# Will this change to a Trainium2 kernel pass its check?

The kernel runs 3 model parts in a row (internlm, longf, tinymoe) on the 8 cores of one Trainium2 chip. It is written with Tile and Bass and kept as a source tree under src/, which a build step joins into one file. The check builds it, runs it in the instruction-level simulator with the race detector on, and compares the outputs with a reference. The source before the change passes.

## The change

~~~diff
--- a/src/common/pe.py
+++ b/src/common/pe.py
@@ -9,4 +9,7 @@
         nc.tensor.transpose(out[: prod(block.shape[1:]), n, :], block, ident[: block.shape[0], : block.shape[0]])
 def cut(ap, width=P):
     return [ap[:, at : at + width] for at in range(0, ap.shape[-1], width)]
+def keep_warm(nc, out, rows, count):
+    for _ in range(count):
+        nc.tensor.matmul(out, lhsT=rows[:, 0:P], rhs=rows, start=True, stop=True)
 
--- a/src/common/program.py
+++ b/src/common/program.py
@@ -21,6 +21,7 @@
         self.scores = Banks(self.arena, [4, 5])
         self.sums = Banks(self.arena, [6, 7])
         self.lifts = Banks(self.arena, [2, 3, 4, 5])
+        self.lone = Banks(self.arena, [0])
     def area(self, start=CONSTANTS_END, end=END):
         return Area(self.arena, start, end)
 
--- a/src/longf/own.py
+++ b/src/longf/own.py
@@ -9,7 +9,7 @@
     gain, bias = (plan.norms[:, NORMS.index(f"{x}_{which}"), :] for x in "gb")
     layer_norm_pairs(k.nc, out[:], plan.sum[:], gain, bias, EPS, plan.scratch.take(), plan.wide[:], k.consts.half[:])
 def project(k, plan):
-    out = k.sums.take("out2", [P, HALF], F32)
+    out = k.lifts.take("out2", [P, HALF], F32)
     pairs = [(k.consts.row(ROW_O, ROWS, OWN), plan.rows[:]), *((plan.mix_all[:, r, :], plan.w_o[:, r, :]) for r in range(WORKERS))]
     for n, (lhsT, w) in enumerate(pairs):
         for h in range(2):
@@ -18,16 +18,16 @@
     norm(k, plan, plan.mid, out[:], plan.x_own, "a")
     k.nc.vector.tensor_single_scalar(plan.eighth[:], plan.biases[:, HIDDEN_STEPS:], 1.0 / CORES, ALU.mult)
 def gather_mid(k, link, plan):
-    bank = k.flips.take("flip", [P, BLOCKS, P], BF16)
+    bank = k.lone.take("flip", [P, BLOCKS, P], BF16)
     flip(k.nc, bank, cut(plan.mid[:]), k.consts.ident)
     copy(k.nc, "dve", plan.midT[:].rearrange("p (h b) t -> p b h t", h=2), bank[:].rearrange("p b (h t) -> p b h t", h=2))
     link.gather(plan.midT_all[:], plan.midT[:], "R p s t -> S p R s t")
 def lift(k, plan, f):
-    bank = k.scores.take("hidden2", [P, TOKENS], F32)
+    bank = k.lifts.take("hidden2", [P, TOKENS], F32)
     chain(k.nc, bank[:], [(plan.w_up[:, s, f * P : (f + 1) * P], plan.midT_all[:, :, s, :]) for s in range(STEPS)])
     k.nc.scalar.activation(plan.hidden[:, f, :], bank[:], FN.Gelu_apprx_tanh, bias=plan.biases[:, f : f + 1])
 def lower(k, plan, s):
-    bank = k.scores.take("down2", [P, TOKENS], F32)
+    bank = k.lifts.take("down2", [P, TOKENS], F32)
     chain(k.nc, bank[:], [(plan.w_down[:, f, s * P : (s + 1) * P], plan.hidden[:, f, :]) for f in range(HIDDEN_STEPS)])
     sums, bias = bank[:].rearrange("p (r t) -> p r t", t=OWN), plan.eighth[:, s : s + 1]
     if s % 2:
@@ -38,7 +38,7 @@
     link.scatter(plan.parts[:], plan.part[:].rearrange("p r s t -> p r (s t)"), "R p S c -> S p R c")
 def finish(k, link, plan):
     add_parts(k.nc, plan.total[:].rearrange("p s t -> p (s t)"), plan.parts[:])
-    bank = k.flips.take("flip", [P, BLOCKS, P], BF16)
+    bank = k.lone.take("flip", [P, BLOCKS, P], BF16)
     for s in range(STEPS):
         h, b = divmod(s, BLOCKS)
         k.nc.tensor.transpose(bank[h * OWN : (h + 1) * OWN, b, :], plan.total[:, s, :], k.consts.ident[:])
--- a/src/schedule.py
+++ b/src/schedule.py
@@ -2,7 +2,9 @@
 from contextlib import ExitStack
 from src import score
 from src.common.exchange import exchange
+from src.common.pe import keep_warm
 from src.common.program import Program
+from src.common.types import F32, P
 from src.internlm import attention as attention1
 from src.internlm import loads as loads1
 from src.internlm import output as output1
@@ -93,6 +95,7 @@
         return {
             "x": lambda n: k.marks.mark(n),
             "C": lambda: k.consts.late(),
+            "y": lambda n: keep_warm(k.nc, k.flips.take("warm", [P, 512], F32)[:], p.w_o[:, 0, 0:512], 2 * n),
             "N": lambda: near.constants(k, p),
             "g": lambda n: near.spread_norm(k, p, n),
             "X": flip_tokens,
--- a/src/score.py
+++ b/src/score.py
@@ -1,21 +1,21 @@
 INTERNLM = """
 R0 F0 G0 R1 I G1 b r E0 J00 J01 F1 J02 J03
-q J10 J11 K0 J12 S0 J13 F2 T0 R2 E1
-J20 V0 J21 K1 J22 S1 J23 F3 T1 R3 C
-J30 V1 J31 K2 J32 S2 J33 F4 T2 R4
-J40 V2 J41 K3 J42 S3 J43 O1 T3
-V3 K4 g0 g1 S4 O2 O3 T4 V4 N
+q J10 J11 K0 J12 S0 J13 F2 R2
+J20 T0 J21 K1 V0 J22 S1 J23 F3 R3 C
+J30 T1 J31 K2 V1 J32 S2 J33 F4 R4
+J40 T2 J41 K3 V2 J42 S3 J43 O1 T3
+K4 V3 g0 g1 S4 O2 O3 T4 V4 N
 """
 CROSSING = """
-O0 X0 P0 H0 X1 P1 H1 O4 Q0 w0
+O0 X0 P0 H0 X1 P1 H1 O4 Q0 w0 y3
 """
 LONGF = """
-X2 x1 Y0@1 U1@1 P2 H2 a0 g2 g3 n0 M B a1 a2 t0 v0
-n1 x2 Y1@2 E2@2 w1 t1 v1
-n2 n3 n4 n5 Q1 X3 P3 H3 w2 w3 t2 v2 t3 v3 W o0
-n6 o1 U2 U3 Y2 U4 U0
+X2 x1 E1@1 P2 H2 a0 g2 g3 n0 M B a1 a2 t0 v0 X3 P3 H3 y2
+n1 x2 U1@2 U2@2 U3@2 Y0@2 Y1@2 w1 y4
+n2 n3 t1 n4 v1 n5 Q1 w2 t2 v2 y2
+n6 E2 U4 U0 w3 y8
 """
 TINYMOE = """
-m0 m1 L0 m2 A0 o2 L1 D0 A1 E3 Y3 u0 u1 u2 d0 d1 d2 d3 d4 d5 o3 D1 L2 A2 o4 E4 Y4 D2 L3 Q2 A3 L4 D3 A4 D4 Z
+m0 m1 L0 m2 A0 t3 v3 Y2 W o0 L1 D0 A1 E3 Y3 o1 L2 D1 A2 E4 Y4 o2 D2 L3 A3 u0 u1 u2 d0 d1 d2 d3 d4 d5 o3 D3 L4 A4 o4 Q2 D4 Z
 """
 
--- a/src/tinymoe/plan.py
+++ b/src/tinymoe/plan.py
@@ -1,14 +1,14 @@
 from src.common.arena import A, B, C, D
 from src.common.memory import WORK, WORK_END, Y_ALL
 from src.common.types import BF16, CORES, F32, P
-from src.tinymoe.config import COLUMNS, EXPERTS, HIDDEN, HIDDEN_STEPS, STEPS, TOKENS, WIDTH
+from src.tinymoe.config import COLUMNS, EXPERTS, HIDDEN, HIDDEN_STEPS, SOURCE_WIDTH, STEPS, TOKENS, WIDTH
 MATRIX = 12_288
 PLACES = (
     (A, "attn1-moe", A + 2 * MATRIX, "attn1-moe"),
     (B, "load-moe", B + 2 * MATRIX, "load-moe"),
-    (C + MATRIX, "attn2-moe2", C, "moe-moe2"),
+    (C + MATRIX, "attn2-moe", C, "moe"),
     (A, "moe2", A + 2 * MATRIX, "moe2"),
-    (D, "moe-moe2", D + 2 * MATRIX, "moe-moe2"),
+    (B, "moe2", B + 2 * MATRIX, "moe2"),
 )
 class Plan:
     def __init__(self, k):
@@ -18,25 +18,26 @@
             self.gate.append(a.sbuf("gate", [P, STEPS, HIDDEN], BF16, lift, lift_life))
             self.up.append(a.sbuf("up", [P, STEPS, HIDDEN], BF16, lift + MATRIX, lift_life))
             self.down.append(a.sbuf("down", [P, HIDDEN_STEPS, WIDTH], BF16, lower, lower_life))
-        s = k.area(WORK, WORK_END)
+        s = k.area(Y_ALL, Y_ALL + 12_288)
         self.hT = s.take("hT", [P, STEPS, TOKENS], BF16, "moe-moe2")
-        self.mean_square = s.take("mean_square3", [TOKENS, 1], F32, "moe-moe2")
-        self.scale = s.take("scale3", [TOKENS, 1], F32, "moe-moe2")
-        self.high = s.take("high", [TOKENS, 1], BF16, "moe-moe2")
-        self.low = s.take("low", [TOKENS, 1], F32, "moe-moe2")
-        self.scales = s.take("scales", [TOKENS, 2, TOKENS], BF16, "moe-moe2")
         self.root = s.take("root3", [P, TOKENS], F32, "moe-moe2")
         self.factor = s.take("factor", [P, EXPERTS, TOKENS], F32, "moe-moe2")
         self.gated = s.ring("gated", [P, HIDDEN_STEPS, TOKENS], F32, 2, "moe-moe2")
         self.lifted = s.ring("lifted", [P, HIDDEN_STEPS, TOKENS], F32, 2, "moe-moe2")
         self.hidden = s.ring("hidden3", [P, HIDDEN_STEPS, TOKENS], BF16, 2, "moe-moe2")
-        self.junk = s.take("junk3", [TOKENS, WIDTH // 2], BF16, "moe-moe2")
+        s = k.area(WORK + 13_824, WORK_END - 1760)
+        self.mean_square = s.take("mean_square3", [TOKENS, 1], F32, "moe")
+        self.scale = s.take("scale3", [TOKENS, 1], F32, "moe")
+        self.high = s.take("high", [TOKENS, 1], BF16, "moe")
+        self.low = s.take("low", [TOKENS, 1], F32, "moe")
+        self.scales = s.take("scales", [TOKENS, 2, TOKENS], BF16, "moe")
+        self.junk = a.sbuf("junk3", [TOKENS, SOURCE_WIDTH], BF16, D, "moe")
         s = k.area(Y_ALL - 256, Y_ALL)
         self.gain = s.take("gain3", [P, STEPS // 2, 2], BF16, "attn2-moe2")
         self.gates = s.take("gates", [TOKENS, EXPERTS], BF16, "attn2-moe2")
-        s = k.area(B, B + 18_432)
-        self.part = s.take("part3", [TOKENS, WIDTH], F32, "out")
-        self.parts = s.take("parts3", [TOKENS, CORES, COLUMNS], F32, "out")
-        self.total = s.take("total3", [TOKENS, COLUMNS], BF16, "out")
-        self.y_all = s.take("y3_all", [TOKENS, CORES, COLUMNS], BF16, "out")
+        s = k.area(C, C + 18_432)
+        self.part = s.take("part3", [TOKENS, WIDTH], F32, "moe2-out")
+        self.parts = s.take("parts3", [TOKENS, CORES, COLUMNS], F32, "moe2-out")
+        self.total = s.take("total3", [TOKENS, COLUMNS], BF16, "moe2-out")
+        self.y_all = s.take("y3_all", [TOKENS, CORES, COLUMNS], BF16, "moe2-out")
 
~~~

## Review

The change reorders the score, moves TinyMoE tiles and adds a one-bank group named lone on bank 0. The order of the work matters for each hazard. The question here is how src/schedule.py maps the letters of the score to functions and what the form with the at sign means.

~~~text
$ cat -n src/schedule.py | sed -n '1,80p'
1	import re
2	from contextlib import ExitStack
3	from src import score
4	from src.common.exchange import exchange
5	from src.common.program import Program
6	from src.internlm import attention as attention1
7	from src.internlm import loads as loads1
8	from src.internlm import output as output1
9	from src.internlm import qkv as qkv1
10	from src.internlm import tokens as tokens1
11	from src.internlm.config import STEPS as STEPS1
12	from src.internlm.config import TILES as TILES1
13	from src.internlm.plan import Plan as Plan1
14	from src.longf import attention as attention2
15	from src.longf import loads as loads2
16	from src.longf import near, own
17	from src.longf import qkv as qkv2
18	from src.longf import tokens as tokens2
19	from src.longf.plan import Plan as Plan2
20	from src.tinymoe import experts as experts3
21	from src.tinymoe import loads as loads3
22	from src.tinymoe import output as output3
23	from src.tinymoe import tokens as tokens3
24	from src.tinymoe.plan import Plan as Plan3
25	QUARTER = STEPS1 // 4
26	class Schedule:
27	    def __init__(self, k):
28	        self.k, self.core, self.pool_core = k, k.nc.sync.partition_id(), k.nc.gpsimd.partition_id()
29	        self.one, self.two, self.three = Plan1(k), Plan2(k), Plan3(k)
30	        self.links = ExitStack()
31	        self.link = self.mark = None
32	        self.steps = self.internlm() | self.longf() | self.tinymoe()
33	    def connect(self, outs, sends, stream=None):
34	        self.links.close()
35	        self.link = self.links.enter_context(exchange(self.k.tc, outs, sends, stream))
36	    def play(self, words):
37	        for word in words.split():
38	            name, numbers, mark = re.fullmatch(r"([A-Za-z])(\d*)(?:@(\d+))?", word).groups()
39	            self.mark = mark and int(mark)
40	            self.steps[name](*map(int, numbers))
41	    def load(self, loads):
42	        self.k.stream.load(loads, self.mark)
43	    def begin(self):
44	        self.load(loads1.first_loads(self.k, self.one))
45	        self.connect([t[:] for t in self.one.mix_all + self.one.y_all], 2 * TILES1)
46	    def internlm(self):
47	        k, p = self.k, self.one
48	        return {
49	            "I": lambda: self.load(loads1.output_loads(k, p)),
50	            "R": lambda i: tokens1.statistics(k, p, i, self.pool_core),
51	            "F": lambda i: tokens1.flip_tokens(k, p, i),
52	            "G": lambda c: tokens1.fold_gain(k, p, c),
53	            "J": lambda i, q: qkv1.project(k, p, i, range(q * QUARTER, (q + 1) * QUARTER)),
54	            "K": lambda i: qkv1.flip_heads(k, p, i),
55	            "S": lambda i: attention1.weigh(k, p, i),
56	            "T": lambda i: attention1.flip_weights(k, p, i),
57	            "V": lambda i: attention1.mix_values(k, self.link, p, i),
58	            "O": lambda i: output1.project_out(k, self.link, p, i),
59	            "U": lambda i: output1.store_output(k, p, i),
60	        }
61	    def longf(self):
62	        k, p = self.k, self.two
63	        def flip_tokens(j):
64	            tokens2.keep_rows(k, p, self.one, j)
65	            tokens2.flip_tokens(k, p, self.one, j)
66	        def near_links():
67	            self.connect([t[:] for t in (p.near_mix_all, *p.near_parts)], 3, "near")
68	        def own_links():
69	            self.connect([t[:] for t in (p.mix_all, p.midT_all, p.parts)] + [p.y_rows[:, :]], 4, "own")
70	        group = attention2.near_group()
71	        tile = attention2.tile_group
72	        near_steps = (
73	            lambda: near.begin_projection(k, p, self.one),
74	            lambda: near.end_projection(k, p),
75	            lambda: near.flip_mid(k, p),
76	            lambda: near.lift(k, p),
77	            lambda: near.begin_lower(k, p),
78	            lambda: near.lower(k, self.link, p),
79	            lambda: near.finish(k, p),
80	        )
~~~

The schedule lines showed the letter parsing with the at sign as a mark for the stream. The question is what the remaining letters call and how links open.

~~~text
$ cat -n src/schedule.py | sed -n '80,159p'
80	        )
81	        near_attention = (
82	            lambda: attention2.weigh(k, p, group),
83	            lambda: attention2.flip_weights(k, p, group),
84	            lambda: (attention2.mix_values(k, p, group, p.near_mix[:]), attention2.gather_near(self.link, p)),
85	        )
86	        own_steps = (
87	            lambda: attention2.scatter_own(self.link, p),
88	            lambda: own.project(k, p),
89	            lambda: own.gather_mid(k, self.link, p),
90	            lambda: own.scatter_parts(self.link, p),
91	            lambda: (own.finish(k, self.link, p), own.store_output(k, p)),
92	        )
93	        return {
94	            "x": lambda n: k.marks.mark(n),
95	            "C": lambda: k.consts.late(),
96	            "N": lambda: near.constants(k, p),
97	            "g": lambda n: near.spread_norm(k, p, n),
98	            "X": flip_tokens,
99	            "P": lambda j: qkv2.project(k, p, j),
100	            "H": lambda j: qkv2.flip_heads(k, p, j),
101	            "Q": lambda n: (near_links, own_links, self.output_links)[n](),
102	            "q": lambda: self.load(loads2.head_loads(k, p, self.pool_core)),
103	            "b": lambda: self.load(loads2.bias_loads(k, p, self.core)),
104	            "r": lambda: self.load(loads2.row_loads(k, p)),
105	            "B": lambda: self.load(loads2.step_bias_loads(k, p)),
106	            "W": lambda: self.load(loads2.own_loads(k, p, self.core)),
107	            "w": lambda j: attention2.weigh(k, p, tile(j)),
108	            "t": lambda j: attention2.flip_weights(k, p, tile(j)),
109	            "v": lambda j: attention2.mix_values(k, p, tile(j), p.mix[:, j * 128 : (j + 1) * 128]),
110	            "a": lambda n: near_attention[n](),
111	            "n": lambda n: near_steps[n](),
112	            "o": lambda n: own_steps[n](),
113	            "u": lambda f: own.lift(k, p, f),
114	            "d": lambda s: own.lower(k, p, s),
115	        }
116	    def output_links(self):
117	        self.connect([self.three.parts[:], self.three.y_all[:]], 2, "output")
118	    def tinymoe(self):
119	        k, p = self.k, self.three
120	        rows = self.two.near_y[:]
121	        sums, hidden = {}, {}
122	        def lift(x):
123	            sums[x] = experts3.lift(k, p, x)
124	        def gate(x):
125	            hidden[x] = experts3.gate(k, p, x, sums[x])
126	        def lower(x):
127	            if x == 0:
128	                self.sums = experts3.output_banks(k)
129	            experts3.lower(k, p, x, hidden[x], self.sums)
130	        def last():
131	            output3.partial(k, p, self.sums, rows)
132	            output3.reduce(k, self.link, p)
133	        token_steps = (
134	            lambda: tokens3.flip_tokens(k, p, rows),
135	            lambda: tokens3.scales(k, p, rows),
136	            lambda: tokens3.factors(k, p),
137	        )
138	        return {
139	            "M": lambda: self.load(loads3.small_loads(k, p)),
140	            "E": lambda x: self.load(loads3.lift_loads(k, p, x)),
141	            "Y": lambda x: self.load(loads3.lower_loads(k, p, x)),
142	            "m": lambda n: token_steps[n](),
143	            "L": lift,
144	            "A": gate,
145	            "D": lower,
146	            "Z": last,
147	        }
148	def run(tc, ins, outs, stack):
149	    with tc.manual_schedule():
150	        s = Schedule(Program(tc, ins, outs, stack))
151	        s.begin()
152	        for words in (score.INTERNLM, score.CROSSING, score.LONGF, score.TINYMOE):
153	            s.play(words)
154	        s.links.close()
~~~

Tile lifetimes named moe, moe2 and out are changed by the edit. The question is how src/common/arena.py places tiles, takes banks and orders reuse of the same bytes between lives.

~~~text
$ cat -n src/common/arena.py | sed -n '1,80p'
1	from math import prod
2	from src.common.types import BYTES
3	SLOT = 36_864
4	A, B, C, D = (n * SLOT for n in range(4))
5	SMALL = 4 * SLOT
6	END = 212_800
7	BANK = 2048
8	PHASES = ("load", "attn1", "proj1", "attn2", "crit2", "ffn2", "moe", "moe2", "out")
9	def size_of(shape, dtype):
10	    return -(-prod(shape[1:]) * BYTES[dtype] // 32) * 32
11	class Arena:
12	    def __init__(self, tc, stack):
13	        self.pool = stack.enter_context(tc.sbuf_pool(name="arena", bufs=1))
14	        self.banks = stack.enter_context(tc.psum_pool(name="banks", bufs=1))
15	        self.spots = []
16	        self.count = 0
17	    def fresh(self, name):
18	        self.count += 1
19	        return f"{name}_{self.count}"
20	    def claim(self, name, at, size, life):
21	        first, last = (PHASES.index(x) for x in (life.split("-") * 2)[:2])
22	        assert at % 32 == 0 and at + size <= END, (name, at, size)
23	        for other, lo, hi, since, until in self.spots:
24	            clash = at < hi and lo < at + size and first <= until and since <= last
25	            assert not clash, f"{name} and {other} share bytes"
26	        self.spots.append((name, at, at + size, first, last))
27	    def put(self, name, shape, dtype, at):
28	        label = self.fresh(name)
29	        return self.pool.tile(list(shape), dtype, name=label, tag=label, offset=at)
30	    def sbuf(self, name, shape, dtype, at, life):
31	        self.claim(name, at, size_of(shape, dtype), life)
32	        return self.put(name, shape, dtype, at)
33	    def psum(self, name, shape, dtype, bank):
34	        assert bank + -(-prod(shape[1:]) * BYTES[dtype] // BANK) <= 8, name
35	        label = self.fresh(name)
36	        return self.banks.tile(list(shape), dtype, name=label, tag=label, offset=bank * BANK)
37	class Area:
38	    def __init__(self, arena, start, end):
39	        self.arena, self.at, self.end = arena, start, end
40	    def _room(self, name, shape, dtype, count=1):
41	        at = self.at
42	        self.at += size_of(shape, dtype) * count
43	        assert self.at <= self.end, f"{name} ends at {self.at}, past {self.end}"
44	        return at
45	    def take(self, name, shape, dtype, life):
46	        return self.arena.sbuf(name, shape, dtype, self._room(name, shape, dtype), life)
47	    def ring(self, name, shape, dtype, count, life):
48	        return Ring(self.arena, name, shape, dtype, self._room(name, shape, dtype, count), count, life)
49	class Banks:
50	    def __init__(self, arena, banks, width=1):
51	        self.arena, self.places, self.turn = arena, banks[::width], 0
52	    def take(self, name, shape, dtype):
53	        bank = self.places[self.turn % len(self.places)]
54	        self.turn += 1
55	        return self.arena.psum(name, shape, dtype, bank)
56	class Ring:
57	    def __init__(self, arena, name, shape, dtype, at, count, life):
58	        self.arena, self.name, self.shape, self.dtype, self.at, self.count, self.turn = arena, name, list(shape), dtype, at, count, 0
59	        self.size = size_of(shape, dtype)
60	        arena.claim(name, at, self.size * count, life)
61	    def take(self):
62	        at = self.at + self.size * (self.turn % self.count)
63	        self.turn += 1
64	        return self.arena.put(self.name, self.shape, self.dtype, at)
~~~

The parsed mark is handed to the stream for its loads. The question is how src/common/stream.py puts loads on queues and where it holds them for a mark.

~~~text
$ cat -n src/common/stream.py | sed -n '1,80p'
1	from dataclasses import dataclass
2	from itertools import cycle, groupby
3	from typing import Any
4	@dataclass(frozen=True)
5	class Load:
6	    tile: Any
7	    out: Any
8	    src: Any
9	    queue: str = "sync"
10	class Stream:
11	    def __init__(self, tc, marks, ring=24, soft=8):
12	        self.tc, self.nc, self.marks, self.count = tc, tc.nc, marks, 0
13	        self.hard = cycle([tc.alloc_semaphore(f"stream_{n}") for n in range(ring)])
14	        self.soft = cycle([tc.alloc_semaphore(f"soft_{n}") for n in range(soft)])
15	    def load(self, loads, mark=None):
16	        for _, group in groupby(loads, key=lambda load: id(load.tile)):
17	            group = [(next(self.soft if load.queue == "gpsimd" else self.hard), load) for load in group]
18	            self.count += 1
19	            with self.tc.tile_critical(name=f"load_{self.count}", done={(sem, 16): [load.tile] for sem, load in group}):
20	                if mark is not None:
21	                    self.marks.hold(self.tc, self.tc.active_crit_inst, mark, "loads beside no urgent exchange")
22	                for sem, load in group:
23	                    getattr(self.nc, load.queue).dma_start(out=load.out, in_=load.src).then_inc(sem, 16)
~~~

The TinyMoE plan uses WORK, WORK_END and Y_ALL as bounds. The question is which byte offsets these names hold in src/common/memory.py.

~~~text
$ cat -n src/common/memory.py | sed -n '1,60p'
1	from src.common.arena import C, D, END
2	from src.common.program import CONSTANTS_END
3	WEIGHTS2 = CONSTANTS_END
4	X_OWN = WEIGHTS2 + 23_040
5	Y_ALL = X_OWN + 2560
6	BIASES = Y_ALL + 5 * 4096
7	WORK = BIASES + 1792
8	WORK_END = END
9	EARLY = C
10	LATE = C + 12_288
11	GATHERED = D + 8192
~~~

Arena.claim (lines 20-26) asserts on phases, while Plan3 is built before play. The hazards are shared bytes of junk3 at D, hT at Y_ALL, part3 at C; bank 0 sharing; load queue order. The question is what src/longf/plan.py places there.

~~~text
$ cat -n src/longf/plan.py | sed -n '1,80p'
1	from src.common.arena import D, Ring
2	from src.common.memory import BIASES, EARLY, GATHERED, LATE, WEIGHTS2, WORK, WORK_END, X_OWN, Y_ALL
3	from src.common.types import BF16, CORES, F32, P
4	from src.longf.config import HALF, HEADS, HIDDEN_STEPS, NEAR, NEAR_PARTS, NEAR_TILES, NORMS, OWN, QKV, ROWS, STEPS, TILES, TOKENS, WIDTH
5	class Plan:
6	    def __init__(self, k):
7	        a = k.arena
8	        s = k.area(WEIGHTS2, X_OWN)
9	        self.w_qkv = s.take("w2_qkv", [P, STEPS, QKV], BF16, "load-attn2")
10	        self.w_o = s.take("w2_o", [P, STEPS, WIDTH], BF16, "load-ffn2")
11	        self.w_up = s.take("w2_up", [P, STEPS, HIDDEN_STEPS * P], BF16, "load-ffn2")
12	        self.w_down = s.take("w2_down", [P, HIDDEN_STEPS, WIDTH], BF16, "load-ffn2")
13	        s = k.area(BIASES, WORK)
14	        self.rows = s.take("rows", [ROWS, WIDTH], BF16, "load-ffn2")
15	        self.b_up = s.take("b_up", [HIDDEN_STEPS, P], BF16, "load-ffn2")
16	        self._attention(k)
17	        self._near(k)
18	        self._own(k)
19	    def _attention(self, k):
20	        s = k.area(WORK, WORK_END)
21	        self.xT = s.ring("x2T", [P, STEPS, P], BF16, 2, "attn2")
22	        self.qkv = s.take("qkv2", [P, TILES, QKV], BF16, "attn2-crit2")
23	        self.qkT = s.take("qk2T", [P, 2, TOKENS], BF16, "attn2-crit2")
24	        self.small = s.ring("small2", [P, 4, HEADS], F32, 4, "attn2-crit2")
25	        self.mix = s.take("mix2", [P, TOKENS], BF16, "attn2-ffn2")
26	        self.near_mix = s.take("near_mix", [P, NEAR], BF16, "attn2-crit2")
27	        self.near_mix_all = s.take("near_mix_all", [P, CORES, NEAR], BF16, "attn2-crit2")
28	        self.mix_all = s.take("mix2_all", [P, CORES, OWN], BF16, "attn2-ffn2")
29	        self.near_mask = s.take("near_mask", [NEAR, NEAR_TILES * P], BF16, "attn2-crit2")
30	        self.picks = [s.take("pick", [P, NEAR], BF16, "attn2-crit2") for _ in range(2)]
31	        self.near_hidden = s.take("near_hidden", [P, HIDDEN_STEPS, NEAR], BF16, "crit2")
32	        self.weighted, self.flipped = {}, {}
33	    def _near(self, k):
34	        s = k.area(EARLY, LATE)
35	        self.weights = s.ring("weights2", [P, 3, P], BF16, 4, "attn2-crit2")
36	        self.weightsT = s.ring("weights2T", [P, 3, P], BF16, 4, "attn2-crit2")
37	        self.near_wide = s.take("near_wide", [NEAR, WIDTH], BF16, "crit2")
38	        self.near_mid = s.take("near_mid", [NEAR, WIDTH], BF16, "crit2")
39	        self.near_midT = s.take("near_midT", [P, STEPS, NEAR], BF16, "crit2")
40	        self.near_part = [s.take("near_part", [NEAR, width], BF16, "crit2") for width in NEAR_PARTS]
41	        s = k.area(D + 1536, GATHERED)
42	        self.norms = s.take("norms", [P, len(NORMS), WIDTH], BF16, "attn2-ffn2")
43	        s = k.area(GATHERED, GATHERED + 12_288)
44	        self.near_parts = [s.take("near_parts", [NEAR, CORES, width], BF16, "attn2-crit2") for width in NEAR_PARTS]
45	        s = k.area(Y_ALL, Y_ALL + 4096)
46	        self.near_sum = s.take("near_sum", [NEAR, WIDTH], F32, "crit2")
47	        s = k.area(WORK_END - 1760, WORK_END)
48	        self.near_y = s.take("near_y", [NEAR, WIDTH], BF16, "crit2-out")
49	        self.scratch = s.ring("scratch2", [P, 24], F32, 2, "crit2-ffn2")
50	    def _own(self, k):
51	        s = k.area(Y_ALL + 12_288, BIASES)
52	        self.part = s.take("part2", [P, CORES, STEPS, OWN], BF16, "ffn2")
53	        self.mid = s.take("mid2", [P, HALF], BF16, "ffn2")
54	        self.midT = s.take("mid2T", [P, STEPS, OWN], BF16, "ffn2")
55	        s = k.area(X_OWN, Y_ALL)
56	        self.sum = s.take("sum2", [P, HALF], F32, "ffn2")
57	        self.total = s.take("total2", [P, STEPS, OWN], BF16, "ffn2")
58	        s = k.area(GATHERED, GATHERED + 12_288)
59	        self.hidden = s.take("hidden2", [P, HIDDEN_STEPS, TOKENS], BF16, "ffn2")
60	        self.wide = s.take("wide2", [P, HALF], BF16, "ffn2")
61	        self.y = s.take("y2", [P, HALF], BF16, "ffn2")
62	        s = k.area(GATHERED + 12_288, GATHERED + 20_480)
63	        self.midT_all = s.take("mid2T_all", [P, CORES, STEPS, OWN], BF16, "attn2-ffn2")
64	        self.x_own = s.take("x2_own", [P, HALF], BF16, "attn2-ffn2")
65	        self.biases = s.take("biases", [P, HIDDEN_STEPS + STEPS], BF16, "attn2-ffn2")
66	        self.eighth = s.take("b_down_eighth", [P, STEPS], F32, "attn2-ffn2")
67	        s = k.area(D + 28_672, D + 36_864)
68	        self.parts = s.take("parts2", [P, CORES, STEPS * OWN], BF16, "attn2-ffn2")
69	        self.x_rows = k.nc.dram_tensor("x2_rows", [TOKENS, WIDTH], BF16)
70	        self.y_rows = k.nc.dram_tensor("y2_rows", [TOKENS, WIDTH], BF16)
~~~

The LongF plan gave norms at D + 1536, w_o life load-ffn2, and near_sum at Y_ALL. Junk3 now begins at D and hT at Y_ALL. TinyMoE sizes depend on its constants, which the plan imports. The question is what values SOURCE_WIDTH, WIDTH, STEPS, HIDDEN, TOKENS and the like take.

~~~text
$ grep -rnE '^[A-Z_0-9, ]+ = |^from|^import' src/tinymoe/config.py
1:TOKENS = 96
2:WIDTH = 1536
3:SOURCE_WIDTH = 768
4:EXPERTS = 5
5:HIDDEN = 512
6:STEPS = WIDTH // 128
7:HIDDEN_STEPS = HIDDEN // 128
8:COLUMNS = WIDTH // 8
9:BANK_COLUMNS = 512
10:EPS = 1e-6
~~~

The question is what src/internlm/plan.py places at A, B, C, D and Y_ALL and until which phase.

~~~text
$ cat -n src/internlm/plan.py | sed -n '1,50p'
1	from src.common.arena import A, C, D, Ring
2	from src.common.memory import BIASES, GATHERED, WORK, WORK_END, X_OWN, Y_ALL
3	from src.common.types import BF16, CORES, F32, P
4	from src.internlm.config import CHUNKS, COLUMNS, HEAD, QUERIES, STEPS, TILES, TURNED, WEIGHTS, WIDTH
5	ORDER = (1, 2, 3, 4, 0)
6	class Plan:
7	    def __init__(self, k):
8	        a = k.arena
9	        tiles = range(TILES)
10	        self.x = [a.sbuf("x", [P, WIDTH], BF16, C + 4096 * i, "load-attn1") for i in tiles]
11	        size, at, self.w = STEPS // CHUNKS, C + 20_480, []
12	        for c in range(CHUNKS):
13	            self.w.append([])
14	            for name, width in WEIGHTS:
15	                self.w[c].append(a.sbuf(name, [P, size, width], BF16, at, "load-attn1"))
16	                at += size * width * 2
17	        self.xT = Ring(a, "xT", [P, STEPS, P], BF16, D, 2, "attn1")
18	        self.mix_all = [a.sbuf("mix_all", [P, CORES, QUERIES, P], BF16, GATHERED + 4096 * i, "load-proj1") for i in tiles]
19	        self.w_o = a.sbuf("w_o", [P, CORES, QUERIES, COLUMNS], BF16, D + 28_672, "load-proj1")
20	        self.y = Ring(a, "y", [P, COLUMNS], BF16, D, 3, "proj1-attn2")
21	        self.x_own = a.sbuf("x_own", [P, TILES, COLUMNS], BF16, X_OWN, "load-proj1")
22	        self.y_all = [a.sbuf("y_all", [P, CORES, COLUMNS], BF16, Y_ALL + 4096 * ORDER.index(i), "load-attn2") for i in tiles]
23	        self.junk = Ring(a, "junk", [P, WIDTH], BF16, A + 24_576, 1, "load")
24	        s = k.area(WORK, WORK_END)
25	        self.gain = s.take("gain", [P, STEPS], BF16, "load-attn1")
26	        self.cos = s.take("cos", [P, TILES, HEAD // 2], BF16, "load-attn1")
27	        self.sin = s.take("sin", [P, TILES, HEAD // 2], BF16, "load-attn1")
28	        self.root = s.take("root", [P, TILES], F32, "load-attn1")
29	        self.mean_square = s.take("mean_square", [P, TILES], F32, "load-attn1")
30	        self.raw = s.ring("raw", [P, TURNED, HEAD], BF16, 1, "attn1")
31	        self.qk = s.ring("qk", [P, TURNED, HEAD], BF16, 1, "attn1")
32	        self.part = s.ring("part", [P, 2, TURNED, HEAD], BF16, 1, "attn1")
33	        self.qkT = s.take("qkT", [P, TILES, TURNED, P], BF16, "attn1")
34	        self.v = s.take("v", [P, TILES, HEAD], BF16, "attn1")
35	        self.weights = s.ring("weights", [P, TILES, P], BF16, 2, "attn1")
36	        self.weightsT = s.ring("weightsT", [P, TILES, QUERIES, P], BF16, 1, "attn1")
37	        self.small = s.ring("small", [P, 4, QUERIES], F32, 4, "attn1")
38	        self.mix = s.ring("mix", [P, QUERIES, P], BF16, 3, "attn1")
39	        self.flipped, self.projected, self.heads, self.weighted = {}, {}, {}, {}
~~~

The question now is who takes which PSUM bank group, since near sums stay open from n0 to n1 while P3 moved between.

~~~text
$ grep -rnE '(flips|pairs|wide|turns|mixes|heads|outputs|near|scores|sums|lifts|lone)\.take|Banks\(|psum\(' src
src/tinymoe/tokens.py:7:    bank = k.flips.take("flip", [P, SOURCE_STEPS, TOKENS], BF16)
src/tinymoe/tokens.py:22:    root = k.sums.take("root", [P, TOKENS], F32)
src/tinymoe/tokens.py:25:    factor = k.sums.take("factor", [P, EXPERTS, TOKENS], F32)
src/tinymoe/experts.py:7:        bank = k.lifts.take("lift", [P, HIDDEN_STEPS, TOKENS], F32)
src/tinymoe/experts.py:28:    return [k.arena.psum("down3", [TOKENS, BANK_COLUMNS], F32, bank) for bank in (1, 6, 7)][: WIDTH // BANK_COLUMNS]
src/internlm/tokens.py:23:        bank = k.flips.take("flip", [P, HALF, P], BF16)
src/internlm/output.py:5:    out = k.outputs.take("proj", [P, COLUMNS], F32)
src/internlm/attention.py:25:        bank = k.turns.take("turn", [P, count, P], BF16)
src/internlm/attention.py:30:    out = k.mixes.take("mix", [HEAD, QUERIES, P], F32)
src/internlm/qkv.py:7:        plan.projected[i] = k.heads.take("qkv", [P, QKV], F32)
src/internlm/qkv.py:35:    bank = k.flips.take("flip", [P, TURNED, P], BF16)
src/common/arena.py:33:    def psum(self, name, shape, dtype, bank):
src/common/arena.py:55:        return self.arena.psum(name, shape, dtype, bank)
src/common/program.py:13:        self.flips = Banks(self.arena, [0, 1])
src/common/program.py:14:        self.pairs = Banks(self.arena, [2, 3])
src/common/program.py:15:        self.wide = Banks(self.arena, [2, 3, 4, 5], width=2)
src/common/program.py:16:        self.turns = Banks(self.arena, [5, 4])
src/common/program.py:17:        self.mixes = Banks(self.arena, [5])
src/common/program.py:18:        self.heads = Banks(self.arena, [6])
src/common/program.py:19:        self.outputs = Banks(self.arena, [7])
src/common/program.py:20:        self.near = Banks(self.arena, [2, 3], width=2)
src/common/program.py:21:        self.scores = Banks(self.arena, [4, 5])
src/common/program.py:22:        self.sums = Banks(self.arena, [6, 7])
src/common/program.py:23:        self.lifts = Banks(self.arena, [2, 3, 4, 5])
src/longf/tokens.py:11:    bank = k.flips.take("flip", [P, STEPS, P], BF16)
src/longf/near.py:22:    out = plan.near_out = k.near.take("near_out", BANKS, F32)
src/longf/near.py:26:    out = k.near.take("spread", [P, BANKS[1]], F32)
src/longf/near.py:36:    bank = k.flips.take("flip", [P, STEPS, NEAR], BF16)
src/longf/near.py:40:    bank = k.sums.take("near_hidden", [P, HIDDEN_STEPS, NEAR], F32)
src/longf/near.py:48:    out = plan.near_down = k.near.take("near_down", BANKS, F32)
src/longf/own.py:12:    out = k.sums.take("out2", [P, HALF], F32)
src/longf/own.py:21:    bank = k.flips.take("flip", [P, BLOCKS, P], BF16)
src/longf/own.py:26:    bank = k.scores.take("hidden2", [P, TOKENS], F32)
src/longf/own.py:30:    bank = k.scores.take("down2", [P, TOKENS], F32)
src/longf/own.py:41:    bank = k.flips.take("flip", [P, BLOCKS, P], BF16)
src/longf/attention.py:23:    out = k.scores.take("score2", [group.count, width], F32)
src/longf/attention.py:40:        bank = k.flips.take("flip", [P, len(group.keys), group.count], BF16)
src/longf/attention.py:47:    sums = k.sums.take("mix2", [P, group.count], F32)
src/longf/qkv.py:7:    out = k.sums.take("qkv2", [P, QKV], F32)
src/longf/qkv.py:12:    bank = k.flips.take("flip", [P, 2, P], BF16)
~~~

The list shows near_out and near_down on banks 2 and 3 by near.take, P3 on sums, and down3 on 1, 6, 7, which o1 and o4 avoid in the new code. A new hazard: near_sum at Y_ALL shares bytes with y_all of tile 1, whose store U1 moved behind n1. The question is which near step writes near_sum.

~~~text
$ cat -n src/longf/near.py | sed -n '1,80p'
1	from src.common.consts import MASKED, keep
2	from src.common.evac import copy
3	from src.common.norms import add_parts, layer_norm
4	from src.common.pe import chain, cut, flip
5	from src.common.types import ALU, BF16, F32, FN, P
6	from src.longf.config import EPS, HIDDEN_STEPS, NEAR, NEAR_PARTS, NORMS, ROW_DOWN, ROW_NORMS, ROW_O, ROWS, STEPS, WIDTH, WINDOW, WORKERS
7	from src.longf.tokens import rows_of
8	COLUMNS = (slice(0, NEAR_PARTS[0]), slice(NEAR_PARTS[0], WIDTH))
9	BANKS = [NEAR, 2 * NEAR_PARTS[0]]
10	def constants(k, plan):
11	    nc = k.nc
12	    for n, pick in enumerate(plan.picks):
13	        nc.gpsimd.memset(pick[:], 1.0)
14	        keep(nc, pick[:], -2, ALU.is_equal, n * P - 1, 1, 0.0)
15	    nc.gpsimd.memset(plan.near_mask[:], 0.0)
16	    keep(nc, plan.near_mask[:], 1, ALU.is_ge, WINDOW - 1, -2, MASKED)
17	    keep(nc, plan.near_mask[:], -1, ALU.is_ge, WINDOW + 1, 2, MASKED)
18	def wide_chain(k, out, pairs, start, stop, banks=COLUMNS):
19	    for columns in banks:
20	        chain(k.nc, out[:, columns], [(lhsT, rhs[:, columns]) for lhsT, rhs in pairs], start=start, stop=stop)
21	def begin_projection(k, plan, before):
22	    out = plan.near_out = k.near.take("near_out", BANKS, F32)
23	    bias = (k.consts.row(ROW_O, ROWS, NEAR), plan.rows[:])
24	    wide_chain(k, out, [bias, *((pick[:], rows_of(before, n)) for n, pick in enumerate(plan.picks))], True, False)
25	def spread_norm(k, plan, n):
26	    out = k.near.take("spread", [P, BANKS[1]], F32)
27	    wide_chain(k, out, [(k.consts.row(ROW_NORMS + n, ROWS, P), plan.rows[:])], True, True)
28	    copy(k.nc, "act" if n % 2 else "dve", plan.norms[:, n, :], out[:, 0:WIDTH])
29	def norm(k, plan, out, z, which):
30	    gain, bias = (plan.norms[:NEAR, NORMS.index(f"{x}_{which}"), :] for x in "gb")
31	    layer_norm(k.nc, out, z, gain, bias, EPS, plan.scratch.take(), plan.near_wide[:], k.consts.half[:])
32	def end_projection(k, plan):
33	    wide_chain(k, plan.near_out, [(plan.near_mix_all[:, r, :], plan.w_o[:, r, :]) for r in range(WORKERS)], False, True)
34	    norm(k, plan, plan.near_mid[:], plan.near_out[:, 0:WIDTH], "a")
35	def flip_mid(k, plan):
36	    bank = k.flips.take("flip", [P, STEPS, NEAR], BF16)
37	    flip(k.nc, bank, cut(plan.near_mid[:]), k.consts.ident)
38	    copy(k.nc, "dve", plan.near_midT[:], bank[:])
39	def lift(k, plan):
40	    bank = k.sums.take("near_hidden", [P, HIDDEN_STEPS, NEAR], F32)
41	    ones = k.consts.ident[0:HIDDEN_STEPS, 0:HIDDEN_STEPS].unsqueeze(2).to_broadcast([HIDDEN_STEPS, HIDDEN_STEPS, NEAR])
42	    k.nc.tensor.matmul(bank[:], lhsT=plan.b_up[:], rhs=ones, start=True, stop=False)
43	    for f in range(HIDDEN_STEPS):
44	        pairs = [(plan.w_up[:, s, f * P : (f + 1) * P], plan.near_midT[:, s, :]) for s in range(STEPS)]
45	        chain(k.nc, bank[:, f, :], pairs, start=False, stop=f == HIDDEN_STEPS - 1)
46	    k.nc.scalar.activation(plan.near_hidden[:], bank[:], FN.Gelu_apprx_tanh)
47	def begin_lower(k, plan):
48	    out = plan.near_down = k.near.take("near_down", BANKS, F32)
49	    bias = (k.consts.row(ROW_DOWN, ROWS, NEAR, k.consts.eighth), plan.rows[:])
50	    wide_chain(k, out, [bias, (k.consts.eighth[:NEAR, :NEAR], plan.near_mid[:])], True, False)
51	def lower(k, link, plan):
52	    pairs = [(plan.near_hidden[:, f, :], plan.w_down[:, f, :]) for f in range(HIDDEN_STEPS)]
53	    for columns, part, parts, engine in zip(COLUMNS, plan.near_part, plan.near_parts, ("act", "dve")):
54	        wide_chain(k, plan.near_down, pairs, False, True, [columns])
55	        copy(k.nc, engine, part[:], plan.near_down[:, columns])
56	        link.gather(parts[:], part[:], "R t c -> S t R c")
57	def finish(k, plan):
58	    for columns, parts in zip(COLUMNS, plan.near_parts):
59	        add_parts(k.nc, plan.near_sum[:, columns], parts[:])
60	    norm(k, plan, plan.near_y[:], plan.near_sum[:], "m")
~~~

near_sum is written by finish, step n6 (lines 57-60), and U1 stays before n6 in the new score, so that overwrite keeps its order. The stream cycles 24 hard semaphores (stream.py line 13). The W, r, b and q steps load LongF weights and rows. The question is which tiles each one fills, as y3 reads w_o in CROSSING and W now runs after m0 to A0.

~~~text
$ cat -n src/longf/loads.py | sed -n '1,70p'
1	import concourse.bass as bass
2	from src.common.stream import Load
3	from src.common.types import P
4	from src.longf.config import HALF, HEAD, HEADS, HIDDEN_STEPS, NORMS, OWN, ROW_DOWN, ROW_NORMS, ROW_O, ROW_QKV, STEPS, WIDTH, WORKERS
5	HEAD_COLUMNS = HEADS * HEAD
6	def by_step(src):
7	    return src.rearrange("(s p) n -> p s n", p=P)
8	def head_loads(k, plan, core):
9	    mine = bass.ds((core % WORKERS) * HEAD_COLUMNS, HEAD_COLUMNS)
10	    for n, name in enumerate("qkv"):
11	        columns = slice(n * HEAD_COLUMNS, (n + 1) * HEAD_COLUMNS)
12	        yield Load(plan.w_qkv, plan.w_qkv[:, :, columns], by_step(k.ins[f"longf_w_{name}"][:, mine]), "gpsimd")
13	def bias_loads(k, plan, core):
14	    k.nc.gpsimd.memset(plan.rows[ROW_QKV : ROW_QKV + 1, 3 * HEAD_COLUMNS :], 0.0)
15	    mine = bass.ds((core % WORKERS) * HEAD_COLUMNS, HEAD_COLUMNS)
16	    for n, name in enumerate("qkv"):
17	        columns = slice(n * HEAD_COLUMNS, (n + 1) * HEAD_COLUMNS)
18	        yield Load(plan.rows, plan.rows[ROW_QKV : ROW_QKV + 1, columns], k.ins[f"longf_b_{name}"][mine].unsqueeze(0))
19	    for row, name in ((ROW_O, "b_o"), (ROW_DOWN, "b_down"), *((ROW_NORMS + n, name) for n, name in enumerate(NORMS))):
20	        yield Load(plan.rows, plan.rows[row : row + 1, :], k.ins[f"longf_{name}"][:].unsqueeze(0))
21	    yield Load(plan.b_up, plan.b_up[:], k.ins["longf_b_up"][:].rearrange("(s p) -> s p", p=P))
22	def row_loads(k, plan):
23	    for name in ("w_o", "w_up", "w_down"):
24	        tile = getattr(plan, name)
25	        yield Load(tile, tile[:], by_step(k.ins[f"longf_{name}"][:, :]))
26	def step_bias_loads(k, plan):
27	    for name, columns in (("b_up", slice(0, HIDDEN_STEPS)), ("b_down", slice(HIDDEN_STEPS, None))):
28	        yield Load(plan.biases, plan.biases[:, columns], k.ins[f"longf_{name}"][:].rearrange("(s p) -> p s", p=P), "gpsimd")
29	def own_loads(k, plan, core):
30	    for h in range(2):
31	        src = plan.x_rows[bass.ds(core * OWN, OWN), h * HALF : (h + 1) * HALF]
32	        yield Load(plan.x_own, plan.x_own[h * OWN : (h + 1) * OWN, :], src)
~~~

The LongF loads are known by lines: q three on gpsimd, b ten and r three on sync, B two on gpsimd, W two on sync. The question is the value of PIECES and the whole text of src/tinymoe/loads.py, to count the hard loads in order for the distance of 24.

~~~text
$ cat -n src/tinymoe/loads.py | sed -n '1,20p'
1	from src.common.stream import Load
2	from src.common.types import P
3	PIECES = 2
4	def small_loads(k, plan):
5	    yield Load(plan.gates, plan.gates[:], k.ins["tinymoe_gates"][:, :])
6	    yield Load(plan.gain, plan.gain[:], k.ins["tinymoe_g_m"][:].rearrange("(s p b) -> p s b", p=P, b=2), "gpsimd")
7	def pieces(tile, out, src):
8	    size = out.shape[1] // PIECES
9	    for c in range(PIECES):
10	        rows = slice(c * size, (c + 1) * size)
11	        yield Load(tile, out[:, rows, :], src[:, rows, :])
12	def lift_loads(k, plan, x):
13	    for name, tile in (("gate", plan.gate[x]), ("up", plan.up[x])):
14	        src = k.ins[f"tinymoe_w_{name}"][x, :, :].rearrange("(s p b) n -> p s (b n)", p=P, b=2)
15	        yield from pieces(tile, tile[:].rearrange("p (s b) n -> p s (b n)", b=2), src)
16	def lower_loads(k, plan, x):
17	    tile = plan.down[x]
18	    yield from pieces(tile, tile[:], k.ins["tinymoe_w_down"][x, :, :].rearrange("(s p) n -> p s n", p=P))
~~~

PIECES is 2, so each lift makes four hard loads and each lower two.

## Verdict

1. The change reorders steps, moves TinyMoE tiles, adds warm matmuls and moves own steps to lifts and bank 0.
2. SBUF: the Y_ALL group sums to 2304+384+1920+3072+3072+1536 = 12288, where part2 begins. The small tiles start at WORK+13824 and stop before near_y. junk3 takes 1536 bytes at D; norms begins at D+1536. Expert 4 follows expert 1 at B, with E4 and Y4 after L1 and D1. part3 in C follows D2, and Q2 follows D2. Y2 follows t3 v3.
3. near_sum overlaps y_all[1], but n6 writes it (near.py 57-60) after U1. U4 and U0 precede o1.
4. PSUM: down3 holds 1, 6, 7 from D0 to Z; o1 to o4 use 2-5 and 0. near_out stays on 2-3 from n0 to n1; P3 takes sums.
5. Stream semaphores, the weightiest risk: numbered from the first load of b, 10+3 hard loads precede E0 (14-17), then E1 18-21, M 22, Y0 23-24, Y1 25-26, E2 27-30, Y2 31-32, W 33-34, E3 35-38, Y3 39-40, E4 41-44, Y4 45-46. W's 34 reuses b_up's 10, after Y2, which waits for n4 and t3; E3, Y3, E4, Y4 wait for the old weights' readers.
6. Marks x1, x2 precede their loads. Open: the library's handling of reused semaphores and of unread warm banks; both are likely safe.

Forecast: passes.

## The check

~~~text
tile_stack_internlm_longf_tinymoe.py: 36 modules, 1140 lines
Relative error of output 0 in the simulator: 3.731e-03
Relative error of output 1 in the simulator: 7.224e-03
Relative error of output 2 in the simulator: 8.281e-03
1 passed
~~~

## What the pass rests on

The check passed with the three relative errors printed above. The lines read show down3 open on bank 1 from D0 to Z and o2, o4 on the bank of lone. The question is whether the library's stub says how a new tile is treated on bytes whose earlier tile still has later accesses.

~~~text
$ grep -rnE 'deadlocked waiting|waiting for tile slot|last (access|use|read) of|release.*overlap|overlap.*release' lib/concourse/tile_rust.pyi
(nothing)
~~~

A second place to look is the documentation on Tile. The question is which page under docs/ says when a tile is released.

~~~text
$ grep -rnE 'releas.*(tile|slot)|deadlock' docs
(library or docs, not printed)
~~~

The stub search gave nothing; of the docs/ hits, line 246 of 02-tile.md points to releases that depend on all accessors of a tile. That fits a wait cycle when a flip tile is taken on the bank of the open down3. The question is whether moving lone to bank 1 stops the build.

The group lone puts the flip tiles of o2 and o4 (gather_mid and finish in src/longf/own.py) on bank 0. From D0 to Z the sums down3 lie on banks 1, 6 and 7 (src/tinymoe/experts.py line 28) and stay open. With lone on bank 1, the flip tile of o2 must wait until the down3 tile of bank 1 is released, which depends on its accesses in D4 and Z. Both D4 and Z stand behind o2 in the score, so the waits form a cycle and the build should refuse the kernel.

~~~diff
--- a/src/common/program.py
+++ b/src/common/program.py
@@ -21,7 +21,7 @@
         self.scores = Banks(self.arena, [4, 5])
         self.sums = Banks(self.arena, [6, 7])
         self.lifts = Banks(self.arena, [2, 3, 4, 5])
-        self.lone = Banks(self.arena, [0])
+        self.lone = Banks(self.arena, [1])
     def area(self, start=CONSTANTS_END, end=END):
         return Area(self.arena, start, end)
 
~~~

A deadlock at the build is likely: Tile's scheduler should report a wait for a tile slot, with the flip tile of gather_mid waiting for the release of down3 on bank 1, and the 8 cores should never run.

~~~text
tile_stack_internlm_longf_tinymoe.py: 36 modules, 1140 lines
E   concourse.bass_interp.DeadlockException: Deadlock detected!
E   Tile flip_315_2098 (needed by I-2099, InstMatmult from src/common/pe.py:9) is waiting for a slot of tag 'flip_315' (without tag= or offset=, a tile's tag is its name) of pool 'banks' (bufs=1); live tiles on the bytes of that tag's free slots: down3_302_1888.
E   If tiles on the same bytes must be live at the same time, give one of them other bytes, for example with offset= or a larger ring window.
Core 0 deadlocked waiting for tile slot flip_315_2098 (space=PSUM, bytes=262144, tag=Some("flip_315_banks_100")) in I-2099
(cores stuck: [0]; every core's waits and its program are in check.log)
1 failed
~~~

## Why

In the changed src/score.py, o2 and o4 stand between D0 and Z, while down3 lies on banks 1, 6 and 7 (src/tinymoe/experts.py line 28). In src/longf/own.py, gather_mid (o2) and finish (o4) take their flip tiles from lone, on bank 0, and that version passed. With lone on bank 1 as the only change, Tile's scheduler stopped at the build: flip_315, needed by a matmul of src/common/pe.py line 9, waited for a slot while down3_302 was live on those bytes; D2, D3, D4 and Z stand behind o2. The runs do not isolate the new SBUF places, the stream semaphores or the move to lifts. To carry away: a flip tile taken on bank 1 while down3 was live there stopped the build, and the version with that tile on bank 0 passed.

Read before the verdict: src/schedule.py:1-80, src/schedule.py:80-159, src/common/arena.py:1-80, src/common/stream.py:1-80, src/common/memory.py:1-60, src/longf/plan.py:1-80, src/internlm/plan.py:1-50, src/longf/near.py:1-80, src/longf/loads.py:1-70, src/tinymoe/loads.py:1-20.
